# Will this change to a Trainium2 kernel pass its check?

The kernel runs 3 model parts in a row (siglip, confl, internlm) on the 8 cores of one Trainium2 chip. It is written with Tile and Bass and kept as a source tree under src/, which a build step joins into one file. The check builds it, runs it in the instruction-level simulator with the race detector on, and compares the outputs with a reference. The source before the change passes.

## The change

~~~diff
--- a/src/common/consts.py
+++ b/src/common/consts.py
@@ -17,6 +17,7 @@
     v.wait_ge(s.con_pool, 1)
     v.drain()
     v.tensor_copy(a["ident32"][:, :], ident[:, :])
+    v.tensor_reduce(a["parity"][:, :], ident[:, :].rearrange("p (n z) -> p z n", z=2), AX.X, ALU.add)
     v.tensor_reduce(fold[:, :], ident[:, :].rearrange("p (g t) -> p t g", g=4), AX.X, ALU.add)
     v.tensor_copy(selg[:, :].rearrange("p (g t) -> p g t", g=4), ident[0:4, 0:4].unsqueeze(2).broadcast_to([4, 4, 32]))
     src = ident[:, :].rearrange("p (g u i) -> p g u i", g=4, u=2)[:, :, 1, :].unsqueeze(1).broadcast_to([128, 2, 4, 16])
--- a/src/common/own.py
+++ b/src/common/own.py
@@ -5,7 +5,7 @@
 ALU = mybir.AluOpType
 BANK = 5
 BIAS = (0, 1, 4, 5, 6, 7)
-DIRECT = ((3, 4), (2, 3, 4, 5))
+DIRECT = ((0, 3, 4), (0, 2, 3, 4, 5))
 HALVED = (2, 5)
 def place(a, h, k, W):
     return a.f32(BANK + h, W) if k in DIRECT[h] else a["xown"][:, h, 0:W]
--- a/src/common/plan.py
+++ b/src/common/plan.py
@@ -13,7 +13,7 @@
     return out
 def constants():
     yield chain(0, 2176, ("ident", BF, 128, 128), ("sel", BF, 128, 2, 32), ("gsum", F, 128, 128), ("selg", BF, 4, 128),
-                ("perm", BF, 128, 128), ("fold", F, 128, 32), ("ident32", F, 128, 128), ("junk", F, 128, 8), ("ones", F, 128, 1))
+                ("perm", BF, 128, 128), ("fold", F, 128, 32), ("ident32", F, 128, 128), ("junk", F, 128, 8), ("ones", F, 128, 1), ("parity", F, 128, 2))
     yield chain(208352, 208896, ("ones1", F, 1, 128), ("eps", F, 1, 2, 2))
     yield chain(2176, 11072, ("biasA", BF, 128, 9), ("gainA", F, 128, 9), ("vecS", F, 128, 64),
                 ("vecC", F, 128, 64), ("taps", F, 128, 17), ("brow", BF, 4, 8, 288), ("qkvb", F, 128, 6))
@@ -40,14 +40,14 @@
     yield chain(68288, 70336, ("inverse", BF, 128, 3, 128))
     yield chain(67776, 86272, ("it1", F, 128, 256), ("it2", F, 128, 128), ("rot", F, 128, 128), ("prod", F, 128, 256), ("vT", BF, 128, 128),
                 ("vN", BF, 128, 128), ("qI", BF, 128, 128, 2), ("sT", F, 128, 256), ("im", F, 128, 6), ("isum", F, 128, 10),
-                ("iP", F, 128, 2, 128), ("iPb", BF, 128, 2, 128), ("idiag", BF, 128, 2, 128), ("iPT", BF, 128, 128, 2), ("mixI", BF, 128, 2, 128), ("y2o", BF, 128, 256),
+                ("iP", F, 128, 2, 128), ("iPz", BF, 128, 2, 2, 2, 64), ("idiag", BF, 128, 2, 128), ("iPT", BF, 128, 2, 64, 2, 2), ("irm", F, 128, 2, 2), ("mixI", BF, 128, 2, 128), ("y2o", BF, 128, 256),
                 ("rms1", F, 128, 1), ("rms", F, 128, 1), ("rscale", F, 128, 1))
 def weights():
     yield chain(86272, 94464, ("normS", BF, 128, 2, 288), ("normL", BF, 128, 10, 256))
     yield chain(94880, 128480, ("sw_qkv", BF, 128, 3, 9, 144), ("sw_o", BF, 128, 2, 1152), ("sw_up", BF, 128, 9, 538), ("sw_down", BF, 128, 5, 1152))
-    yield chain(94464, 102656, ("v0", BF, 128, 32, 128))
-    yield chain(102656, 110848, ("v1", BF, 128, 32, 128))
-    yield chain(112096, 128480, ("v2", BF, 128, 32, 128), ("v3", BF, 128, 32, 128))
+    yield chain(94464, 102656, ("v0", BF, 128, 16, 2, 128))
+    yield chain(102656, 110848, ("v1", BF, 128, 16, 2, 128))
+    yield chain(112096, 128480, ("v2", BF, 128, 16, 2, 128), ("v3", BF, 128, 16, 2, 128))
     yield chain(128480, 175584, ("cw_f1up", BF, 128, 8, 512), ("cw_f1down", BF, 128, 4, 1024), ("cw_qkv", BF, 128, 3, 8, 128), ("cw_o", BF, 128, 1, 1024),
                 ("cw_pw1", BF, 128, 2, 8, 128), ("cw_pw2", BF, 128, 1, 1024), ("cw_f2up", BF, 128, 8, 512), ("cw_f2down", BF, 128, 4, 1024))
     yield chain(128480, 144864, ("iw_q", BF, 128, 16, 256), ("iw_k", BF, 128, 16, 128), ("iw_v", BF, 128, 16, 128))
--- a/src/common/sems.py
+++ b/src/common/sems.py
@@ -3,7 +3,7 @@
 vec_in1 vec_in2 vec_in3 qk_pe qk_dve qk_act v_pe
 v_act v_dve res_pe h1_act h1_dve vec_in cst_dve vec_pe vec_dve rot_pe rot_dve
 rot_act tab_pe tab_dve norm_in row_in glu_pe glu_act glu_dve cv_pe cv_dve cv_tr
-cv_act sent sent0 il_rms norm_in2 y2_pe y2_act kt_pe kt_act il_pe il_dve il_act il_sq fold_dve il_fold
+cv_act sent sent0 il_rms il_rm il_pt norm_in2 y2_pe y2_act kt_pe kt_act il_pe il_dve il_act il_sq fold_dve il_fold
 fold_pe fold_w fold_k hand_pe y_dve""".split()
 HALVES = ["own_pe", "own_dve", "own_act", "res_in"]
 REMOTE = ["gat0", "gat1", "sct00", "sct01", "sct10", "sct11", "conv", "yout0", "yout1", "yout2", "last", "free", "hello", "rms"]
--- a/src/confl/chain.py
+++ b/src/confl/chain.py
@@ -6,7 +6,7 @@
     own.total(nc, a, s, h, k, W)
     own.update(nc, a, s, h, k, W, factor)
 def handover(nc, a, s, h, k, Ws):
-    v, t, x, y, ps = nc.vector, nc.tensor, a["xown"][:, h, :], a[f"y0_{h}"], a.f32(own.BANK + h, Ws)
+    v, t, x, y, ps, new = nc.vector, nc.tensor, a["xown"][:, h, :], a[f"y0_{h}"], a.f32(own.BANK + h, Ws), a.f32(7, W)
     own.seed(nc, a, s, h, k, Ws)
     own.total(nc, a, s, h, k, Ws)
     v.drain()
@@ -14,10 +14,10 @@
     v.tensor_tensor(y[:, :], ps, x[:, 0:Ws], own.ALU.add).then_inc(s.y_dve, 1)
     t.wait_ge(s.y_dve, h + 1)
     for g, lo, n, src, first in MOVES:
-        t.matmul(ps[32 * g : 32 * g + 32, lo : lo + n], a["ident"][:, 32 * src : 32 * src + 32], y[:, first : first + n], start=True, stop=True, skip_group_check=True)
-    own.epsilon(nc, a, h, k, False).then_inc(s.hand_pe, 1)
+        i = t.matmul(new[32 * g : 32 * g + 32, lo : lo + n], a["ident"][:, 32 * src : 32 * src + 32], y[:, first : first + n], start=True, stop=True, skip_group_check=True)
+    i.then_inc(s.hand_pe, 1)
     v.wait_ge(s.hand_pe, h + 1)
-    v.tensor_copy(x[:, 0:W], ps[:, 0:W])
+    v.tensor_copy(x[:, 0:W], new)
     v.drain()
     own.rows(nc, a, s, h, x[:, 0:W])
 def norm(a, n):
--- a/src/internlm/mix.py
+++ b/src/internlm/mix.py
@@ -20,16 +20,20 @@
 def values(nc, a, s, stream):
     t, n = nc.tensor, B // 2
     t.wait_ge(s.il_dve, 6)
-    t.wait_ge(s.il_act, 3)
+    t.wait_ge(s.il_act, 6)
+    weights = a["iPT"][:, :, :, :, :].rearrange("p g n x z -> p n x z g")
     for half, bank in enumerate(BANKS):
         ps, mine = a.f32(bank, 2 * n), slice(half * n, half * n + n)
         out = ps.rearrange("p (g b) -> p b g", g=2)
         t.matmul(ps.rearrange("p (g b) -> p g b", g=2), a["vN"][:, :], a["idiag"][:, :, mine], start=True, stop=False, skip_group_check=True)
-        for b in range(B)[mine]:
+        for b in range(half * n, half * n + n, 2):
             part, c = divmod(b, plan.VB)
-            if b % plan.KB == 0 and b // plan.KB in plan.VAL:
-                t.wait_ge(*stream.at(plan.VAL[b // plan.KB]))
-            x = t.matmul(out[:, b - half * n, :], a[f"v{part}"][:, c, :], a["iPT"][:, b, :], start=False, stop=b % n == n - 1, skip_group_check=True)
+            if b % plan.KB == 0:
+                for which in (0, 100):
+                    t.wait_ge(*stream.at(plan.VAL[b // plan.KB] + which))
+            for i in range(2):
+                last = b % n == n - 2 and i == 1
+                x = t.matmul(out[:, b % n : b % n + 2, :], a[f"v{part}"][:, c // 2, i, :], weights[:, b // 2, i, :, :], start=False, stop=last, skip_group_check=True)
         x.then_inc(s.il_pe, 1)
         nc.vector.wait_ge(s.il_pe, 10 + half)
         nc.vector.tensor_copy(a["mixI"][:, :, mine], ps.rearrange("p (g b) -> p g b", g=2)).then_inc(s.il_dve, 1)
--- a/src/internlm/plan.py
+++ b/src/internlm/plan.py
@@ -1,5 +1,5 @@
 KEY = range(40, 48)
-VAL = {first: 50 + first for first in range(7)}
+VAL = range(50, 58)
 W = range(60, 66)
 WO = 66
 KB, KQ, VB = 16, 8, 32
@@ -12,11 +12,13 @@
     src = ins["internlm_k_past"].rearrange("(c b) k (q r) e -> c (b k q) (r e)", b=KB, q=KQ)
     for c in chunks:
         stream.load(eng, KEY[c], a["kTc"][:, KB * c : KB * c + KB, :].rearrange("p b e -> p (b e)"), src[c, :, :])
-def values(eng, a, stream, ins, first, end):
-    src = ins["internlm_v_past"].rearrange("b k s e -> s (b k) e")
-    c, lo = divmod(KB * first, VB)
-    n = KB * (end - first)
-    stream.load(eng, VAL[first], a[f"v{c}"][:, lo : lo + n, :], src[:, KB * first : KB * end, :])
+def values(eng, a, stream, ins, chunks):
+    for c in chunks:
+        src = ins["internlm_v_past"][KB * c : KB * c + KB].rearrange("(n z) k (p x) e -> z p (n k) (x e)", z=2, x=2)
+        part, lo = divmod(KB * c, VB)
+        for z in range(2):
+            out = a[f"v{part}"][64 * z : 64 * z + 64, lo // 2 : lo // 2 + KB // 2, :, :].rearrange("p n x e -> p n (x e)")
+            stream.load(eng, VAL[c] + 100 * (1 - z), out, src[z])
 def weights(eng, a, stream, ins):
     for i, n in enumerate("qkv"):
         for t in range(2):
--- a/src/internlm/scores.py
+++ b/src/internlm/scores.py
@@ -58,18 +58,27 @@
     d.drain()
     d.reciprocal(t[:, 6:8], t[:, 4:6])
     d.drain()
-    for g in range(2):
-        x = d.tensor_scalar(a["iPb"][:, g, :], a["iP"][:, g, :], t[:, 6 + g : 7 + g], None, ALU.mult)
+    rm = a["irm"]
+    d.tensor_tensor(rm[:, :, :], t[:, 6:8].unsqueeze(1).broadcast_to([128, 2, 2]), a["parity"][:, :].unsqueeze(2).broadcast_to([128, 2, 2]), ALU.mult).then_inc(s.il_rm, 1)
+    d.drain()
+    sc.wait_ge(s.il_rm, 1)
+    for z in range(2):
+        p = a["iP"][:, :, :].rearrange("b g (p x) -> b g x p", x=2)
+        x = d.tensor_scalar(a["iPz"][:, 0, :, z, :], p[:, 0], rm[:, z, 0:1], None, ALU.mult)
+        y = sc.activation(a["iPz"][:, 1, :, z, :], p[:, 1], ACT.Copy, scale=rm[:, z, 1:2])
     x.then_inc(s.il_dve, 1)
+    y.then_inc(s.il_act, 1)
     d.tensor_scalar(t[:, 8:10], t[:, 2:4], r, None, ALU.mult)
     d.drain()
     for g in range(2):
         d.tensor_scalar(a["idiag"][:, g, :], a["ident"][:, :], t[:, 8 + g : 9 + g], t[:, 6 + g : 7 + g], ALU.mult, ALU.mult)
-    nc.tensor.wait_ge(s.il_dve, 5)
-    pt = a.b16(4, 256)
-    for g in range(2):
-        x = nc.tensor.transpose(pt[:, g * 128 : g * 128 + 128], a["iPb"][:, g, :], a["ident"][:, :])
-    x.then_inc(s.il_pe, 1)
-    d.wait_ge(s.il_pe, 9)
-    d.tensor_copy(a["iPT"][:, :, :], pt.rearrange("p (g b) -> p b g", g=2)).then_inc(s.il_dve, 1)
+    for g, (ready, bank, eng, done) in enumerate(((s.il_dve, 4, d, s.il_dve), (s.il_act, 6, sc, s.il_act))):
+        nc.tensor.wait_ge(ready, 5)
+        pt = a.b16(bank, 256)
+        for x in range(2):
+            i = nc.tensor.transpose(pt[:, x * 128 : x * 128 + 128], a["iPz"][:, g, x, :, :].rearrange("b z p -> b (z p)"), a["ident"][:, :])
+        i.then_inc(s.il_pt, 1)
+        eng.wait_ge(s.il_pt, g + 1)
+        src, out = pt.rearrange("p (x n z) -> p n x z", x=2, z=2), a["iPT"][:, g, :, :, :]
+        (eng.copy if g else eng.tensor_copy)(out, src).then_inc(done, 1)
 
--- a/src/prologue.py
+++ b/src/prologue.py
@@ -38,7 +38,7 @@
 def bulk(nc, a, s, stream, ins, rows, pid):
     wait = lambda sem, n: nc.sync.wait_ge(sem, ARRIVE * n)
     keys = lambda *r: iplan.keys(nc.sync, a, stream, ins, range(*r))
-    values = lambda *r: iplan.values(nc.sync, a, stream, ins, *r)
+    values = lambda *r: iplan.values(nc.sync, a, stream, ins, range(*r))
     wait(s.gat[1], 1)
     splan.load_rest(nc, a, s, stream, ins)
     cplan.load_first(nc, a, stream, ins)
@@ -59,7 +59,7 @@
     wait(s.gat[1], 4)
     cplan.load_gated(nc, a, s, ins, pid)
     iplan.weights(nc.sync, a, stream, ins)
-    values(0, 1)
+    values(2)
     wait(s.sct[1][1], 4)
     keys(6, 7)
     wait(s.gat[1], 5)
@@ -68,15 +68,14 @@
     wait(s.conv, 1)
     cplan.load_last(nc.sync, a, stream, ins, cplan.F2DOWN)
     wait(s.sct[1][1], 5)
+    values(2, 3)
+    wait(s.gat[0], 6)
+    values(3, 4)
+    wait(s.sct[1][1], 6)
+    values(4, 5)
+    wait(s.gat[1], 7)
     iplan.last(nc.sync, a, stream, ins)
-    wait(s.gat[0], 6)
-    values(1, 2)
-    wait(s.sct[1][1], 6)
-    for c in (2, 3, 4):
-        values(c, c + 1)
-    wait(s.gat[1], 7)
-    values(5, 6)
-    values(6, 8)
+    values(5, 8)
 def columns(nc, a, s, vs, vt, vc):
     ps = a.f32(7, vs.w)
     nc.tensor.wait_ge(s.col_act, 1)
--- a/src/schedule.py
+++ b/src/schedule.py
@@ -31,10 +31,12 @@
     warm(nc, a, 5, 4)
     schain.settle(nc, a, s, 0)
     own.launch(nc, a, s, 0, 0, 288)
+    own.save(nc, a, s, 0, 0, 288)
     schain.collect(nc, a, s, 1)
     warm(nc, a, 4, 4)
     schain.settle(nc, a, s, 1)
     own.launch(nc, a, s, 1, 0, 288)
+    own.save(nc, a, s, 1, 0, 288)
     warm(nc, a, 7, 4)
     up_bias = a["vecS"][:, vs.col["b_up"] : vs.col["b_up"] + 4], S("b_up_t")
     sff.up(nc, a, s, stream, 0, up_bias, {})
@@ -54,6 +56,7 @@
     nc.tensor.wait_ge(s.tab_dve, 3)
     key(0)
     nc.tensor.wait_ge(s.up_act, 14)
+    warm(nc, a, 9, 0)
     up1(1, {2: lambda: got(0, 2, 0.5), 3: lambda: go(0, 2, 1)})
     down1(1, {})
     nc.gpsimd.wait_ge(s.sct[1][1], ARRIVE * 3)
@@ -63,6 +66,7 @@
     got(1, 2, 0.5, True)
     go(1, 2, 1)
     nc.tensor.wait_ge(s.kt_act, 4)
+    warm(nc, a, 10, 0)
     cqkv.project(nc, a, s, stream, 0, 4, C1)
     out(1, 2)
     cqkv.rotate(nc, a, s, 0)
@@ -108,6 +112,7 @@
         for c in (5, 6) if h else ():
             key(c)
         keep(h, 4)
+    warm(nc, a, 7, 2)
     up2 = lambda j, h, hooks: ff.up(nc, a, s, stream, h, "f2", 18 + 4 * j, 6, C("b_f2up"), cplan.F2UP, hooks)
     down2 = lambda j, h, hooks, later=None: ff.down(nc, a, s, stream, h, "f2", 18 + 4 * j, (48 + 4 * j, 36 + 4 * j, 12), cplan.F2DOWN, hooks, later)
     for t in range(2):
~~~

## Review

The diff changes DIRECT in src/common/own.py, the tile chains in src/common/plan.py, the handover bank and the value loads. How does own.py place, seed, total and save its tiles, and where do DIRECT and BANK decide a read?

~~~text
$ cat -n src/common/own.py | sed -n '1,80p'
1	from concourse import mybir
2	from src.common import exchange
3	from src.common.exchange import ARRIVE
4	from src.common.rsqrt import rsqrt1
5	ALU = mybir.AluOpType
6	BANK = 5
7	BIAS = (0, 1, 4, 5, 6, 7)
8	DIRECT = ((3, 4), (2, 3, 4, 5))
9	HALVED = (2, 5)
10	def place(a, h, k, W):
11	    return a.f32(BANK + h, W) if k in DIRECT[h] else a["xown"][:, h, 0:W]
12	def ones(a, h, k):
13	    return (a["selh"], a["selgh"]) if k in DIRECT[h] and k in HALVED else (a["sel"], a["selg"])
14	def stat(a, h):
15	    return a.bank[BANK + h][:, 500:502]
16	def epsilon(nc, a, h, k, first):
17	    return nc.tensor.matmul(stat(a, h), a["ones1"][:, :], a["eps"][:, int(k > 0), :], start=first, stop=False, skip_group_check=True)
18	def seed(nc, a, s, h, k, W):
19	    t, ps, direct = nc.tensor, a.f32(BANK + h, W), k in DIRECT[h]
20	    t.wait_ge(s.own_dve[h], 2 * k + 2)
21	    t.wait_ge(s.own_act[h], sum(j < k for j in DIRECT[h]))
22	    if direct:
23	        t.matmul(ps, a["ident32"][:, :], a["xown"][:, h, 0:W], start=True, stop=False, skip_group_check=True)
24	    epsilon(nc, a, h, k, not direct)
25	    t.matmul(ps, ones(a, h, k)[1][:, :], a["brow"][:, BIAS[k], 0:W], start=False, stop=False, skip_group_check=True)
26	def total(nc, a, s, h, k, W):
27	    t, ps, recv, sel = nc.tensor, a.f32(BANK + h, W), a[f"recv{h}"], ones(a, h, k)[0]
28	    for u in range(2):
29	        t.wait_ge(s.sct[h][u], ARRIVE * (k + 1))
30	        for g in range(4):
31	            i = t.matmul(ps[32 * g : 32 * g + 32, :], sel[:, u, :], recv[:, u, g * W : g * W + W], start=False, stop=u == 1, skip_group_check=True)
32	    i.then_inc(s.own_pe[h], 1)
33	def add(nc, a, s, h, k, W, factor):
34	    v, x = nc.vector, a["xown"][:, h, 0:W]
35	    v.drain()
36	    v.wait_ge(s.own_pe[h], 2 * k + 2)
37	    if k not in DIRECT[h]:
38	        v.scalar_tensor_tensor(x, a.f32(BANK + h, W), factor, x, ALU.mult, ALU.add)
39	        v.drain()
40	def update(nc, a, s, h, k, W, factor=1.0):
41	    add(nc, a, s, h, k, W, factor)
42	    rows(nc, a, s, h, place(a, h, k, W))
43	def rows(nc, a, s, h, x):
44	    v, st, mv = nc.vector, a["st"][:, h, :], a["mv"][:, h, :]
45	    v.bn_stats(st, x)
46	    v.drain()
47	    v.bn_aggr(mv, st)
48	    v.drain()
49	    v.scalar_tensor_tensor(mv[:, 1:2], mv[:, 0:1], mv[:, 0:1], mv[:, 1:2], ALU.mult, ALU.add).then_inc(s.own_dve[h], 1)
50	def average(nc, a, s, h, k):
51	    nc.tensor.wait_ge(s.own_dve[h], 2 * k + 3)
52	    nc.tensor.matmul(stat(a, h), a["gsum"][:, :], a["mv"][:, h, :], start=False, stop=True, skip_group_check=True).then_inc(s.own_pe[h], 1)
53	def moments(nc, a, s, h, k):
54	    v, ps, tot = nc.vector, stat(a, h), a["tot"][:, h, :]
55	    v.wait_ge(s.own_pe[h], 2 * k + 3)
56	    v.tensor_scalar(tot[:, 2:3], ps[:, 0:1], ps[:, 0:1], ps[:, 1:2], ALU.mult, ALU.subtract)
57	    return ps[:, 0:1], rsqrt1(v, tot[:, 2:3], a["nw"][:, h, :])
58	def normalize(nc, a, s, h, k, W, gain, bias):
59	    v, xn, tmp = nc.vector, a[f"xn{h}"][:, 0:W], a[f"tmp{h}"][:, 0:W]
60	    mean, r = moments(nc, a, s, h, k)
61	    v.scalar_tensor_tensor(tmp, place(a, h, k, W), mean, gain, ALU.subtract, ALU.mult)
62	    v.drain()
63	    v.scalar_tensor_tensor(xn, tmp, r, bias, ALU.mult, ALU.add)
64	    turn(nc, a, s, h, W)
65	def turn(nc, a, s, h, W):
66	    v, xn, K = nc.vector, a[f"xn{h}"][:, 0:W], W // 32
67	    v.drain()
68	    v.transpose(a[f"hsend{h}"][:, 0:W].rearrange("p (c t) -> p c t", c=K), xn.rearrange("p (q c) -> p c q", c=K)).then_inc(s.own_dve[h], 1)
69	def save(nc, a, s, h, k, W):
70	    nc.scalar.wait_ge(s.own_dve[h], 2 * k + 4)
71	    nc.scalar.copy(a["xown"][:, h, 0:W], place(a, h, k, W)).then_inc(s.own_act[h], 1)
72	def launch(nc, a, s, h, k, W, hold=True):
73	    nc.gpsimd.wait_ge(s.own_dve[h], 2 * k + 4)
74	    exchange.gather(nc, s, a[f"hall{h}"][:, :, 0:W], a[f"hsend{h}"][:, 0:W], s.gat[h])
75	    if hold:
76	        nc.gpsimd.wait_ge(s.gat[h], ARRIVE * (k + 2))
~~~

own.py shows DIRECT places the value in PSUM bank 5+h (line 11), skips the add into xown (line 37), and raises the own_act wait of seed (line 21). How do handover and the other confl chain steps use them?

~~~text
$ cat -n src/confl/chain.py | sed -n '1,60p'
1	from src.common import own
2	from src.confl.config import W
3	MOVES = ((0, 0, 256, 0, 0), (1, 0, 32, 0, 256), (1, 32, 224, 1, 0), (2, 0, 64, 1, 224), (2, 64, 192, 2, 0), (3, 0, 96, 2, 192), (3, 96, 160, 3, 0))
4	def collect(nc, a, s, h, k, factor, seeded=False):
5	    seeded or own.seed(nc, a, s, h, k, W)
6	    own.total(nc, a, s, h, k, W)
7	    own.update(nc, a, s, h, k, W, factor)
8	def handover(nc, a, s, h, k, Ws):
9	    v, t, x, y, ps = nc.vector, nc.tensor, a["xown"][:, h, :], a[f"y0_{h}"], a.f32(own.BANK + h, Ws)
10	    own.seed(nc, a, s, h, k, Ws)
11	    own.total(nc, a, s, h, k, Ws)
12	    v.drain()
13	    v.wait_ge(s.own_pe[h], 2 * k + 2)
14	    v.tensor_tensor(y[:, :], ps, x[:, 0:Ws], own.ALU.add).then_inc(s.y_dve, 1)
15	    t.wait_ge(s.y_dve, h + 1)
16	    for g, lo, n, src, first in MOVES:
17	        t.matmul(ps[32 * g : 32 * g + 32, lo : lo + n], a["ident"][:, 32 * src : 32 * src + 32], y[:, first : first + n], start=True, stop=True, skip_group_check=True)
18	    own.epsilon(nc, a, h, k, False).then_inc(s.hand_pe, 1)
19	    v.wait_ge(s.hand_pe, h + 1)
20	    v.tensor_copy(x[:, 0:W], ps[:, 0:W])
21	    v.drain()
22	    own.rows(nc, a, s, h, x[:, 0:W])
23	def norm(a, n):
24	    return a["normL"][:, 2 * n, :], a["normL"][:, 2 * n + 1, :]
25	def settle(nc, a, s, h, k, n):
26	    own.average(nc, a, s, h, k)
27	    own.normalize(nc, a, s, h, k, W, *norm(a, n))
28	def final(nc, a, s, h, k):
29	    v, x, tmp, (gain, bias) = nc.vector, own.place(a, h, k, W), a[f"tmp{h}"][:, 0:W], norm(a, 4)
30	    mean, r = own.moments(nc, a, s, h, k)
31	    v.scalar_tensor_tensor(tmp, x, mean, gain, own.ALU.subtract, own.ALU.mult)
32	    v.drain()
33	    v.scalar_tensor_tensor(a[f"y1_{h}"][:, :], tmp, r, bias, own.ALU.mult, own.ALU.add).then_inc(s.y_dve, 1)
~~~

The lines read so far do not show where tiles lie in memory. Which offsets does src/common/plan.py give to the chains that take parity, iPz, iPT and irm?

~~~text
$ cat -n src/common/plan.py | sed -n '1,75p'
1	from concourse import mybir
2	BF, F = mybir.dt.bfloat16, mybir.dt.float32
3	SLAB = 208896
4	def chain(o, end, *items):
5	    out = {}
6	    for name, dtype, *shape in items:
7	        n = 4 if dtype == F else 2
8	        for s in shape[1:]:
9	            n *= s
10	        out[name] = (o, shape, dtype)
11	        o += -(-n // 32) * 32
12	    assert o <= end, (items[0][0], o, end)
13	    return out
14	def constants():
15	    yield chain(0, 2176, ("ident", BF, 128, 128), ("sel", BF, 128, 2, 32), ("gsum", F, 128, 128), ("selg", BF, 4, 128),
16	                ("perm", BF, 128, 128), ("fold", F, 128, 32), ("ident32", F, 128, 128), ("junk", F, 128, 8), ("ones", F, 128, 1))
17	    yield chain(208352, 208896, ("ones1", F, 1, 128), ("eps", F, 1, 2, 2))
18	    yield chain(2176, 11072, ("biasA", BF, 128, 9), ("gainA", F, 128, 9), ("vecS", F, 128, 64),
19	                ("vecC", F, 128, 64), ("taps", F, 128, 17), ("brow", BF, 4, 8, 288), ("qkvb", F, 128, 6))
20	def owner():
21	    both = lambda name, dtype, n: ((name + "0", dtype, 128, n), (name + "1", dtype, 128, n))
22	    yield chain(11072, 22528, ("xown", F, 128, 2, 288), *both("xn", BF, 288), *both("tmp", F, 288),
23	                *both("hsend", BF, 288), ("st", F, 128, 2, 6), ("mv", F, 128, 2, 2), ("tot", F, 128, 2, 4), ("nw", F, 128, 2, 8),
24	                *both("y0_", BF, 288), *both("y1_", BF, 256), ("y2", BF, 128, 256),
25	                ("selh", BF, 128, 2, 32), ("selgh", BF, 4, 128))
26	def exchange():
27	    both = lambda name, *shape: ((name + "0", BF, *shape), (name + "1", BF, *shape))
28	    yield chain(22528, 55296, *both("hall", 128, 8, 288), *both("part", 128, 2, 1152), *both("recv", 128, 2, 1152), *both("hid", 128, 5, 256))
29	    yield chain(50176, 55296, ("y2all", BF, 128, 8, 256))
30	    yield chain(31744, 40960, ("h1", BF, 128, 9, 512))
31	    yield chain(50176, 55296, ("x64", BF, 64, 1152))
32	def scratch():
33	    yield chain(55296, 67776, ("qT", BF, 128, 2, 512), ("kT", BF, 128, 2, 512), ("V", BF, 128, 4, 144), ("P", BF, 128, 3, 512),
34	                ("PT", BF, 128, 2, 512), ("mixT", BF, 128, 2, 512), ("sm", F, 128, 4, 4))
35	    yield chain(55296, 67776, ("rowS", BF, 1, 5632))
36	    yield chain(67776, 86272, ("cs", BF, 128, 2, 4, 32), ("cexp", BF, 128, 8, 128), ("cosT", BF, 128, 512), ("sinT", BF, 128, 512),
37	                ("swap", BF, 128, 128), ("diag", BF, 128, 15, 128), ("uT", BF, 128, 526), ("qraw", BF, 128, 512), ("kraw", BF, 128, 512),
38	                ("vraw", BF, 128, 2, 256), ("rt", F, 128, 2, 256), ("sig", F, 128, 2, 256), ("cst", F, 128, 4, 6), ("cmv", F, 128, 4, 2),
39	                ("csq", F, 128, 2, 4), ("ctot", F, 128, 2, 4), ("cstall", F, 128, 8, 8), ("cn", BF, 128, 4, 128))
40	    yield chain(68288, 70336, ("inverse", BF, 128, 3, 128))
41	    yield chain(67776, 86272, ("it1", F, 128, 256), ("it2", F, 128, 128), ("rot", F, 128, 128), ("prod", F, 128, 256), ("vT", BF, 128, 128),
42	                ("vN", BF, 128, 128), ("qI", BF, 128, 128, 2), ("sT", F, 128, 256), ("im", F, 128, 6), ("isum", F, 128, 10),
43	                ("iP", F, 128, 2, 128), ("iPb", BF, 128, 2, 128), ("idiag", BF, 128, 2, 128), ("iPT", BF, 128, 128, 2), ("mixI", BF, 128, 2, 128), ("y2o", BF, 128, 256),
44	                ("rms1", F, 128, 1), ("rms", F, 128, 1), ("rscale", F, 128, 1))
45	def weights():
46	    yield chain(86272, 94464, ("normS", BF, 128, 2, 288), ("normL", BF, 128, 10, 256))
47	    yield chain(94880, 128480, ("sw_qkv", BF, 128, 3, 9, 144), ("sw_o", BF, 128, 2, 1152), ("sw_up", BF, 128, 9, 538), ("sw_down", BF, 128, 5, 1152))
48	    yield chain(94464, 102656, ("v0", BF, 128, 32, 128))
49	    yield chain(102656, 110848, ("v1", BF, 128, 32, 128))
50	    yield chain(112096, 128480, ("v2", BF, 128, 32, 128), ("v3", BF, 128, 32, 128))
51	    yield chain(128480, 175584, ("cw_f1up", BF, 128, 8, 512), ("cw_f1down", BF, 128, 4, 1024), ("cw_qkv", BF, 128, 3, 8, 128), ("cw_o", BF, 128, 1, 1024),
52	                ("cw_pw1", BF, 128, 2, 8, 128), ("cw_pw2", BF, 128, 1, 1024), ("cw_f2up", BF, 128, 8, 512), ("cw_f2down", BF, 128, 4, 1024))
53	    yield chain(128480, 144864, ("iw_q", BF, 128, 16, 256), ("iw_k", BF, 128, 16, 128), ("iw_v", BF, 128, 16, 128))
54	    yield chain(144864, 153056, ("iw_o", BF, 128, 16, 256))
55	    yield chain(175584, SLAB, ("kTc", BF, 128, 128, 128))
56	    yield chain(191968, 208352, ("rowT", BF, 1, 2048), ("sg_qkv", BF, 128, 3, 9, 144))
57	    yield chain(175584, 191968, ("rowC", BF, 1, 4096))
58	def tables():
59	    for part in (constants, owner, exchange, scratch, weights):
60	        yield from part()
~~~

Hazards so far: il_pe loses its transpose increment while mix.py still waits 10+half; il_act counts 5 and 6; bank 7 in handover. Which lines in src/internlm/scores.py stand between the scores, softmax and the transposes, and which engines carry them and write iP?

~~~text
$ cat -n src/internlm/scores.py | sed -n '1,80p'
1	from concourse import mybir
2	from src.common import mlp
3	from src.common.exchange import ARRIVE
4	from src.internlm.config import B, SCALE
5	ALU = mybir.AluOpType
6	ACT = mybir.ActivationFunctionType
7	AX = mybir.AxisListType
8	LATE = 96
9	def cached(nc, a, s, hook):
10	    t, ps = nc.tensor, a.f32(2, 256)
11	    out = ps.rearrange("p (g b) -> p b g", g=2)
12	    for bank in (2, 3):
13	        mlp.free(nc, s, bank)
14	    t.wait_ge(s.il_dve, 2)
15	    for b in range(B):
16	        if b == LATE:
17	            t.wait_ge(s.il_dve, 3)
18	            for g in range(2):
19	                x = t.matmul(fresh(a)[:, g : g + 1], a["prod"][:, g * B : g * B + B], a["ones"][:, 0:1], start=True, stop=True, skip_group_check=True)
20	            x.then_inc(s.il_pe, 1)
21	        x = t.matmul(out[:, b, :], a["kTc"][:, b, :], a["qI"][:, b, :], start=b == 0, stop=b == B - 1, skip_group_check=True)
22	    x.then_inc(s.il_pe, 1)
23	    nc.scalar.wait_ge(s.il_pe, 6)
24	    nc.scalar.copy(a["sT"][:, :], ps).then_inc(s.il_act, 1)
25	    t.wait_ge(s.il_act, 1)
26	    t.transpose(a.b16(6, B), a["vT"][:, :], a["ident"][:, :]).then_inc(s.il_pe, 1)
27	    nc.scalar.wait_ge(s.il_pe, 7)
28	    nc.scalar.copy(a["vN"][:, :], a.b16(6, B)).then_inc(s.il_act, 1)
29	    t.wait_ge(s.il_act, 2)
30	    for g in range(2):
31	        x = t.transpose(a.f32(3, 256)[:, g * 128 : g * 128 + 128], a["sT"][:, g * 128 : g * 128 + 128], a["ident32"][:, :])
32	    x.then_inc(s.il_pe, 1)
33	    hook()
34	def fresh(a):
35	    return a.bank[1][:, 256:258]
36	def softmax(nc, a, s, gap):
37	    v, sc = a.f32(3, 256).rearrange("p (g s) -> p g s", g=2), nc.scalar
38	    d, m, t, r, scale = nc.vector, a["im"], a["isum"], a["rms"][:, 0:1], a["rscale"][:, 0:1]
39	    sn = m[:, 4:6]
40	    d.wait_ge(s.rms, ARRIVE)
41	    d.tensor_scalar(scale, r, SCALE, None, ALU.mult)
42	    d.wait_ge(s.il_pe, 5)
43	    d.tensor_scalar(sn, fresh(a), r, None, ALU.mult)
44	    d.wait_ge(s.il_pe, 8)
45	    d.tensor_reduce(m[:, 0:2], v, AX.X, ALU.max)
46	    d.drain()
47	    d.tensor_tensor(m[:, 0:2], m[:, 0:2], sn, ALU.max)
48	    d.drain()
49	    d.tensor_scalar(m[:, 2:4], m[:, 0:2], scale, -1.0, ALU.mult, ALU.mult).then_inc(s.il_dve, 1)
50	    sc.wait_ge(s.il_dve, 4)
51	    for g in range(2):
52	        sc.activation(a["iP"][:, g, :], v[:, g, :], ACT.Exp, bias=m[:, 2 + g : 3 + g], scale=scale, accum_out=t[:, g : g + 1])
53	        x = sc.activation(t[:, 2 + g : 3 + g], sn[:, g : g + 1], ACT.Exp, bias=m[:, 2 + g : 3 + g], scale=scale)
54	    x.then_inc(s.il_act, 1)
55	    gap()
56	    d.wait_ge(s.il_act, 4)
57	    d.tensor_tensor(t[:, 4:6], t[:, 0:2], t[:, 2:4], ALU.add)
58	    d.drain()
59	    d.reciprocal(t[:, 6:8], t[:, 4:6])
60	    d.drain()
61	    for g in range(2):
62	        x = d.tensor_scalar(a["iPb"][:, g, :], a["iP"][:, g, :], t[:, 6 + g : 7 + g], None, ALU.mult)
63	    x.then_inc(s.il_dve, 1)
64	    d.tensor_scalar(t[:, 8:10], t[:, 2:4], r, None, ALU.mult)
65	    d.drain()
66	    for g in range(2):
67	        d.tensor_scalar(a["idiag"][:, g, :], a["ident"][:, :], t[:, 8 + g : 9 + g], t[:, 6 + g : 7 + g], ALU.mult, ALU.mult)
68	    nc.tensor.wait_ge(s.il_dve, 5)
69	    pt = a.b16(4, 256)
70	    for g in range(2):
71	        x = nc.tensor.transpose(pt[:, g * 128 : g * 128 + 128], a["iPb"][:, g, :], a["ident"][:, :])
72	    x.then_inc(s.il_pe, 1)
73	    d.wait_ge(s.il_pe, 9)
74	    d.tensor_copy(a["iPT"][:, :, :], pt.rearrange("p (g b) -> p b g", g=2)).then_inc(s.il_dve, 1)
~~~

The part of src/internlm/mix.py before and after values is not yet known. Which tiles and banks does it read, and what do its il_pe, il_act and il_dve waits expect after values?

~~~text
$ cat -n src/internlm/mix.py | sed -n '1,80p'
1	from src.common import exchange, mlp, outputs
2	from src.common.exchange import ARRIVE
3	from src.common.warm import warm
4	from src.internlm import plan
5	from src.internlm.config import B
6	BANKS = (7, 4)
7	OUT = 0
8	def residual(nc, a, s):
9	    mlp.free(nc, s, 2)
10	    nc.tensor.wait_ge(s.y_dve, 3)
11	    nc.tensor.matmul(a.f32(2, 256), a["perm"][:, :], a["y1_1"][:, :], start=True, stop=True).then_inc(s.y2_pe, 1)
12	    nc.scalar.wait_ge(s.y2_pe, 1)
13	    nc.scalar.copy(a["y2"][:, :], a.f32(2, 256)).then_inc(s.y2_act, 1)
14	    s.pieces[2] = (s.y2_act, 1)
15	def columns(a):
16	    return a["recv1"][:, 0:1, 0:256]
17	def scatter(nc, a, s):
18	    nc.gpsimd.wait_ge(s.y2_act, 1)
19	    exchange.scatter(nc, s, columns(a), a["y2"][:, :].unsqueeze(1), s.free)
20	def values(nc, a, s, stream):
21	    t, n = nc.tensor, B // 2
22	    t.wait_ge(s.il_dve, 6)
23	    t.wait_ge(s.il_act, 3)
24	    for half, bank in enumerate(BANKS):
25	        ps, mine = a.f32(bank, 2 * n), slice(half * n, half * n + n)
26	        out = ps.rearrange("p (g b) -> p b g", g=2)
27	        t.matmul(ps.rearrange("p (g b) -> p g b", g=2), a["vN"][:, :], a["idiag"][:, :, mine], start=True, stop=False, skip_group_check=True)
28	        for b in range(B)[mine]:
29	            part, c = divmod(b, plan.VB)
30	            if b % plan.KB == 0 and b // plan.KB in plan.VAL:
31	                t.wait_ge(*stream.at(plan.VAL[b // plan.KB]))
32	            x = t.matmul(out[:, b - half * n, :], a[f"v{part}"][:, c, :], a["iPT"][:, b, :], start=False, stop=b % n == n - 1, skip_group_check=True)
33	        x.then_inc(s.il_pe, 1)
34	        nc.vector.wait_ge(s.il_pe, 10 + half)
35	        nc.vector.tensor_copy(a["mixI"][:, :, mine], ps.rearrange("p (g b) -> p g b", g=2)).then_inc(s.il_dve, 1)
36	def gather(nc, a, s):
37	    nc.gpsimd.wait_ge(s.il_dve, 8)
38	    exchange.gather(nc, s, a["hall0"][:, :, 0:256], a["mixI"][:, :, :].rearrange("p g b -> p (g b)"), s.gat[0])
39	def project(nc, a, s, stream, arrived):
40	    t, ps = nc.tensor, a.f32(OUT, 256)
41	    t.wait_ge(*stream.at(plan.WO))
42	    t.wait_ge(s.free, ARRIVE)
43	    t.matmul(ps, a["ident"][:, :], columns(a)[:, 0, :], start=True, stop=False, skip_group_check=True)
44	    warm(nc, a, 10, 1)
45	    t.wait_ge(s.gat[0], ARRIVE * arrived)
46	    for k in range(16):
47	        r, g = divmod(k, 2)
48	        x = t.matmul(ps, a["hall0"][:, r, g * 128 : g * 128 + 128], a["iw_o"][:, k, :], start=False, stop=k == 15, skip_group_check=True)
49	    x.then_inc(s.il_pe, 1)
50	    nc.vector.wait_ge(s.il_pe, 12)
51	    nc.vector.tensor_copy(a["y2o"][:, :], ps).then_inc(s.il_dve, 1)
52	    nc.gpsimd.wait_ge(s.il_dve, 9)
53	    outputs.send_columns(nc, s, a["y2all"], a["y2o"][:, :], s.last)
~~~

mix.py line 34 waits il_pe 10 and 11, while the diff moves the transpose increment of scores.py line 72 to il_pt. Where are all il_pe increments and waits?

~~~text
$ grep -rnE 'il_pe\b' src
src/internlm/mix.py:33:        x.then_inc(s.il_pe, 1)
src/internlm/mix.py:34:        nc.vector.wait_ge(s.il_pe, 10 + half)
src/internlm/mix.py:49:    x.then_inc(s.il_pe, 1)
src/internlm/mix.py:50:    nc.vector.wait_ge(s.il_pe, 12)
src/internlm/spread.py:19:    nc.tensor.matmul(a.f32(BANK, 1), a["gsum"][:, :], a["mv"][:, 1, 0:1], start=True, stop=True).then_inc(s.il_pe, 1)
src/internlm/spread.py:22:    v.wait_ge(s.il_pe, 1)
src/internlm/scores.py:20:            x.then_inc(s.il_pe, 1)
src/internlm/scores.py:22:    x.then_inc(s.il_pe, 1)
src/internlm/scores.py:23:    nc.scalar.wait_ge(s.il_pe, 6)
src/internlm/scores.py:26:    t.transpose(a.b16(6, B), a["vT"][:, :], a["ident"][:, :]).then_inc(s.il_pe, 1)
src/internlm/scores.py:27:    nc.scalar.wait_ge(s.il_pe, 7)
src/internlm/scores.py:32:    x.then_inc(s.il_pe, 1)
src/internlm/scores.py:42:    d.wait_ge(s.il_pe, 5)
src/internlm/scores.py:44:    d.wait_ge(s.il_pe, 8)
src/internlm/scores.py:72:    x.then_inc(s.il_pe, 1)
src/internlm/scores.py:73:    d.wait_ge(s.il_pe, 9)
src/internlm/qkv.py:32:        m and x.then_inc(s.il_pe, 1)
src/internlm/qkv.py:33:    nc.scalar.wait_ge(s.il_pe, 4)
src/internlm/qkv.py:47:    v.wait_ge(s.il_pe, 2)
src/internlm/qkv.py:49:    v.wait_ge(s.il_pe, 3)
src/common/sems.py:6:cv_act sent sent0 il_rms norm_in2 y2_pe y2_act kt_pe kt_act il_pe il_dve il_act il_sq fold_dve il_fold
~~~

src/internlm/qkv.py line 32 increments il_pe inside a loop under the condition m. How many increments does that loop yield, and what do il_act and il_dve receive there?

~~~text
$ cat -n src/internlm/qkv.py | sed -n '1,75p'
1	from concourse import mybir
2	from src.common import tokens
3	from src.common.exchange import ARRIVE
4	from src.internlm import plan
5	from src.internlm.config import B, K
6	ALU = mybir.AluOpType
7	OUT = ((0, 0), (0, B), (1, 0), (7, 0))
8	HALF = (slice(0, 64), slice(64, 128))
9	def fold(nc, a, s, stream, gains, t):
10	    v = nc.vector
11	    for i in range(3):
12	        v.wait_ge(*stream.at(plan.W[2 * i + t]))
13	    t and v.drain()
14	    for part in (a["iw_q"], a["iw_k"], a["iw_v"]):
15	        for c in range(K):
16	            w, g = part[:, c, :], gains[:, c : c + 1]
17	            if t:
18	                x = v.scalar_tensor_tensor(w, part[:, K + c, :], g, w, ALU.mult, ALU.add)
19	            else:
20	                x = v.tensor_scalar(w, w, g, None, ALU.mult)
21	    x.then_inc(s.il_fold, 1)
22	def project(nc, a, s, arrived):
23	    t = nc.tensor
24	    t.wait_ge(s.il_fold, 2)
25	    t.wait_ge(s.kt_act, 16)
26	    t.wait_ge(s.gat[1], ARRIVE * arrived)
27	    for m, (bank, lo) in enumerate(OUT):
28	        part, first = ((a["iw_q"], 0), (a["iw_q"], B), (a["iw_k"], 0), (a["iw_v"], 0))[m]
29	        for c in range(K):
30	            w = part[:, c, first : first + B]
31	            x = t.matmul(a.bank[bank][:, lo : lo + B], w, tokens.tile(a["hall1"], c, 1), start=c == 0, stop=c == K - 1)
32	        m and x.then_inc(s.il_pe, 1)
33	    nc.scalar.wait_ge(s.il_pe, 4)
34	    nc.scalar.copy(a["vT"][:, :], a.f32(7, B)).then_inc(s.il_act, 1)
35	def angles(nc, a):
36	    nc.vector.tensor_scalar(a["taps"][HALF[1], 16:17], a["taps"][HALF[1], 16:17], -1.0, None, ALU.mult)
37	def turn(nc, a, ps, tmp, out):
38	    v, cos, sin = nc.vector, a["taps"][:, 15:16], a["taps"][:, 16:17]
39	    for z in range(2):
40	        v.tensor_scalar(tmp[HALF[z], :], ps[HALF[1 - z], :], sin[HALF[1 - z], :], None, ALU.mult)
41	    v.drain()
42	    return v.scalar_tensor_tensor(out, ps, cos, tmp, ALU.mult, ALU.add)
43	def rotate(nc, a, s):
44	    v = nc.vector
45	    q = a["qI"][:, :, :].rearrange("p b g -> p g b")
46	    by_group = lambda t: t.rearrange("p (g b) -> p g b", g=2)
47	    v.wait_ge(s.il_pe, 2)
48	    turn(nc, a, by_group(a.f32(0, 2 * B)), by_group(a["it1"][:, :]), q).then_inc(s.il_dve, 1)
49	    v.wait_ge(s.il_pe, 3)
50	    turn(nc, a, a.f32(1, B), a["it2"][:, 0:B], a["rot"][:, :])
51	    v.drain()
52	    k = a["rot"][:, :].unsqueeze(1).broadcast_to([128, 2, B])
53	    v.tensor_tensor(by_group(a["prod"][:, :]), q, k, ALU.mult).then_inc(s.il_dve, 1)
~~~

il_pe counts 1 (spread.py 19), 3 (qkv.py 32), 4 (scores.py 20, 22, 26, 32), so 8 before values. The two increments of mix.py 33 then reach 10, short of the 11 awaited at line 34. The il_act wait rises to 6 in mix.py and to 5 in scores.py. Which lines in src raise or await il_act or il_dve?

~~~text
$ grep -rnE 'il_(act|dve)\b' src
src/internlm/mix.py:22:    t.wait_ge(s.il_dve, 6)
src/internlm/mix.py:23:    t.wait_ge(s.il_act, 3)
src/internlm/mix.py:35:        nc.vector.tensor_copy(a["mixI"][:, :, mine], ps.rearrange("p (g b) -> p g b", g=2)).then_inc(s.il_dve, 1)
src/internlm/mix.py:37:    nc.gpsimd.wait_ge(s.il_dve, 8)
src/internlm/mix.py:51:    nc.vector.tensor_copy(a["y2o"][:, :], ps).then_inc(s.il_dve, 1)
src/internlm/mix.py:52:    nc.gpsimd.wait_ge(s.il_dve, 9)
src/internlm/spread.py:10:    v.transpose(a["hsend1"][:, 0:256].rearrange("p (c t) -> p c t", c=8), y.rearrange("p (q c) -> p c q", c=8)).then_inc(s.il_dve, 1)
src/internlm/spread.py:13:    nc.gpsimd.wait_ge(s.il_dve, 1)
src/internlm/scores.py:14:    t.wait_ge(s.il_dve, 2)
src/internlm/scores.py:17:            t.wait_ge(s.il_dve, 3)
src/internlm/scores.py:24:    nc.scalar.copy(a["sT"][:, :], ps).then_inc(s.il_act, 1)
src/internlm/scores.py:25:    t.wait_ge(s.il_act, 1)
src/internlm/scores.py:28:    nc.scalar.copy(a["vN"][:, :], a.b16(6, B)).then_inc(s.il_act, 1)
src/internlm/scores.py:29:    t.wait_ge(s.il_act, 2)
src/internlm/scores.py:49:    d.tensor_scalar(m[:, 2:4], m[:, 0:2], scale, -1.0, ALU.mult, ALU.mult).then_inc(s.il_dve, 1)
src/internlm/scores.py:50:    sc.wait_ge(s.il_dve, 4)
src/internlm/scores.py:54:    x.then_inc(s.il_act, 1)
src/internlm/scores.py:56:    d.wait_ge(s.il_act, 4)
src/internlm/scores.py:63:    x.then_inc(s.il_dve, 1)
src/internlm/scores.py:68:    nc.tensor.wait_ge(s.il_dve, 5)
src/internlm/scores.py:74:    d.tensor_copy(a["iPT"][:, :, :], pt.rearrange("p (g b) -> p b g", g=2)).then_inc(s.il_dve, 1)
src/internlm/qkv.py:34:    nc.scalar.copy(a["vT"][:, :], a.f32(7, B)).then_inc(s.il_act, 1)
src/internlm/qkv.py:48:    turn(nc, a, by_group(a.f32(0, 2 * B)), by_group(a["it1"][:, :]), q).then_inc(s.il_dve, 1)
src/internlm/qkv.py:53:    v.tensor_tensor(by_group(a["prod"][:, :]), q, k, ALU.mult).then_inc(s.il_dve, 1)
src/common/sems.py:6:cv_act sent sent0 il_rms norm_in2 y2_pe y2_act kt_pe kt_act il_pe il_dve il_act il_sq fold_dve il_fold
~~~

The lines read so far do not show where src/schedule.py issues values, gather and project after softmax. In which order does it issue values, gather and project, and which arrived count does project await?

~~~text
$ cat -n src/schedule.py | sed -n '156,200p'
156	    norms = nc.dram_tensor("norms", [10, 1024], BF)
157	    done = {(s.fin, 1): [full[0][:, :]], (s.fin1, 1): [full[2][:, :]], (s.fin3, 1): [full[1][:, :]], (s.fin2, 1): a.listed(None, range(8)) + [norms[:, :]]}
158	    with tc.tile_critical(name="layers", done=done):
159	        pid = prologue.first(nc, a, s, stream, ins, vs, vc, vt, norms[:, :])
160	        start.run(nc, a, s, stream, a["vecS"][:, vs.col["b_q"] :], lambda: prologue.first_columns(nc, a, s, vs), lambda: prologue.columns(nc, a, s, vs, vt, vc),
161	                  lambda: prologue.small(nc, a, s, stream, ins))
162	        prologue.bulk(nc, a, s, stream, ins, norms[:, :], pid)
163	        blocks(nc, a, s, stream, vs, vc, full)
164	        tail(nc, a, s, full)
165	        mix.values(nc, a, s, stream)
166	        mix.gather(nc, a, s)
167	        own.rows(nc, a, s, 0, own.place(a, 0, 5, 256))
168	        own.average(nc, a, s, 0, 5)
169	        chain.final(nc, a, s, 0, 5)
170	        nc.gpsimd.wait_ge(s.y_dve, 4)
171	        outputs.send(nc, s, s.yout2, (full[1], a["y1_0"][:, :], 0))
172	        outputs.arrived(nc.scalar, s.yout2, 1)
173	        nc.scalar.nop().then_inc(s.fin3, 1)
174	        mix.project(nc, a, s, stream, 7)
175	        outputs.arrived(nc.sync, s.yout0, 2)
176	        nc.sync.nop().then_inc(s.fin, 1)
177	        nc.gpsimd.wait_ge(s.sent, 16 * (1 + 24 + 15 + 2))
178	        nc.gpsimd.wait_ge(s.sent0, outputs.ENGINES.bit_count() * 5)
179	        nc.gpsimd.wait_ge(s.hello, 16)
180	        outputs.arrived(nc.gpsimd, s.last, 1)
181	        nc.gpsimd.nop().then_inc(s.fin2, 1)
182	    for i in (0, 2, 1):
183	        outputs.store(nc.sync, rows[i], full[i], pid < 1)
184	    nc.sync.dma_start(out=outs[2][:, :], in_=a["y2all"][:, :, :].rearrange("p q w -> p (q w)"), cond=pid < 1)
~~~

project (mix.py 45) waits gat[0], whose last gather waits il_dve 8. With k=0 direct, seed reads xown on the tensor engine. Who writes xown, and who waits res_in?

~~~text
$ grep -rnE 'xown|res_in|own_dve|own_act' src
src/common/plan.py:22:    yield chain(11072, 22528, ("xown", F, 128, 2, 288), *both("xn", BF, 288), *both("tmp", F, 288),
src/common/own.py:11:    return a.f32(BANK + h, W) if k in DIRECT[h] else a["xown"][:, h, 0:W]
src/common/own.py:20:    t.wait_ge(s.own_dve[h], 2 * k + 2)
src/common/own.py:21:    t.wait_ge(s.own_act[h], sum(j < k for j in DIRECT[h]))
src/common/own.py:23:        t.matmul(ps, a["ident32"][:, :], a["xown"][:, h, 0:W], start=True, stop=False, skip_group_check=True)
src/common/own.py:34:    v, x = nc.vector, a["xown"][:, h, 0:W]
src/common/own.py:49:    v.scalar_tensor_tensor(mv[:, 1:2], mv[:, 0:1], mv[:, 0:1], mv[:, 1:2], ALU.mult, ALU.add).then_inc(s.own_dve[h], 1)
src/common/own.py:51:    nc.tensor.wait_ge(s.own_dve[h], 2 * k + 3)
src/common/own.py:68:    v.transpose(a[f"hsend{h}"][:, 0:W].rearrange("p (c t) -> p c t", c=K), xn.rearrange("p (q c) -> p c q", c=K)).then_inc(s.own_dve[h], 1)
src/common/own.py:70:    nc.scalar.wait_ge(s.own_dve[h], 2 * k + 4)
src/common/own.py:71:    nc.scalar.copy(a["xown"][:, h, 0:W], place(a, h, k, W)).then_inc(s.own_act[h], 1)
src/common/own.py:73:    nc.gpsimd.wait_ge(s.own_dve[h], 2 * k + 4)
src/common/sems.py:8:HALVES = ["own_pe", "own_dve", "own_act", "res_in"]
src/confl/chain.py:9:    v, t, x, y, ps = nc.vector, nc.tensor, a["xown"][:, h, :], a[f"y0_{h}"], a.f32(own.BANK + h, Ws)
src/siglip/qkv.py:45:            t.wait_ge(s.own_dve[1], 2)
src/siglip/entry.py:8:        nc.scalar.dma_start(out=a["x64"][16 * t : 16 * t + 16, :], in_=src).then_inc(s.res_in[t // 2], 16)
src/siglip/entry.py:11:    nc.tensor.wait_ge(s.res_in[h], 32)
src/siglip/entry.py:26:        nc.vector.tensor_copy(a["xown"][:, h, 0:W], a.f32(h, W))
~~~

entry.py line 26 writes xown on the vector engine. With il_pe at 8 before values, how does the changed kernel end?

## Verdict

1. The change pairs batches in the value product, holds k=0 in PSUM, moves the handover to bank 7 and signals the transposes of scores.py on il_pt instead of il_pe.
2. Before, il_pe ran 1 (spread.py 19), plus 3 (qkv.py 32), plus 4 (scores.py 20, 22, 26, 32), plus 1 (scores.py 72): 9. The halves in mix.py 33 made 10 and 11, as line 34 awaits.
3. Now it is 8 before values, and the halves make 9 and 10. The vector engine passes 10 after the second half and stops at 11. One mixI copy brings il_dve from 6 to 7; gather awaits 8 (mix.py 37). The next il_pe increment is mix.py 49, behind the gat[0] wait of line 45, which likely needs that gather. The src grep showed no other increment. This decides the outcome.
4. il_act closes: qkv.py 34, scores.py 24, 28, 54 give 4, then 5 and 6.
5. k=0: xown is written in entry.py 26; own.py 21 waits for save before k=1.
6. Bank 7: average (own.py 51) waits for rows, issued after the x copy. Seed's epsilon stays in bank 5+h.
7. Memory: parity ends at 2144 of 2176; the internlm chain ends at 77728 of 86272.

Forecast: deadlock.

## The check

~~~text
tile_stack_siglip_confl_internlm.py: 41 modules, 1606 lines
E   concourse.bass_interp.DeadlockException: Deadlock detected!
Core 3 deadlocked waiting for Sem165 (il_dve), sem=7 is_ge 8 in I-4420
Core 3 deadlocked waiting for Sem97 (barrier_Pool_Activation_PE_DVE_SP_release), sem=0 is_ge 1 in I-5680: ACT EventSemaphore wait:S[barrier_Pool_Activation_PE_DVE_SP_release]>=1  update:S[barrier_Pool_Activation_PE_DVE_SP_release]--1 layer=timed_kernel
Core 3 deadlocked waiting for Sem177 (own_dve0), sem=12 is_ge 13 in I-4427
Core 3 deadlocked waiting for Sem164 (il_pe), sem=10 is_ge 11 in I-4418
Core 3 deadlocked waiting for Sem121 (fin2), sem=0 is_ge 1 in I-5442:  SP DMACopy no_sync_deps=[I-5441] wait:S[fin2]>=1 out=[dt.bfloat16@out_2_set:R[SP_tmp_5607][[2048, 128], [1, 2048]], R64[SP_bcreg1_lo:SP_bcreg1_hi]] in=[dt.bfloat16@timed_kernel/y2all_139_set:[[2048, 128], [1, 2048]], R64[SP_bcreg1_lo:SP_bcreg1_hi]] queue=qSPDynamicHW mode=Copy oob_is_err=False cce_op=AluOpType.bypass single_packet=False ant_dge_precooked=True  update:S[DMAHW3_88]+=16 layer=timed_kernel
(cores stuck: [0, 1, 2, 3, 4, 5, 6, 7]; every core's waits and its program are in check.log)
1 failed
~~~

## Finding the cause

The run deadlocked: il_pe stands at 10 against 11 and il_dve at 7 against 8, as counted from the printed lines. Do waits lowered by one in mix.py let the kernel finish?

The change to src/internlm/scores.py replaced the transposes' il_pe increment with increments of il_pt, so il_pe is 8 before values: 1 in spread.py line 19, 3 in qkv.py line 32, 4 in scores.py. The two halves in mix.values give 9 and 10, yet the vector waits there still ask for 10 and 11. The first mixI copy runs late and brings il_dve to 7; the second waits for ever. mix.gather then stays at il_dve 8 on gpsimd, and own.rows, behind the stuck vector wait, leaves own_dve0 at 12. The wait for 12 in mix.project is too high by one as well.

~~~diff
--- a/src/internlm/mix.py
+++ b/src/internlm/mix.py
@@ -35,7 +35,7 @@
                 last = b % n == n - 2 and i == 1
                 x = t.matmul(out[:, b % n : b % n + 2, :], a[f"v{part}"][:, c // 2, i, :], weights[:, b // 2, i, :, :], start=False, stop=last, skip_group_check=True)
         x.then_inc(s.il_pe, 1)
-        nc.vector.wait_ge(s.il_pe, 10 + half)
+        nc.vector.wait_ge(s.il_pe, 9 + half)
         nc.vector.tensor_copy(a["mixI"][:, :, mine], ps.rearrange("p (g b) -> p g b", g=2)).then_inc(s.il_dve, 1)
 def gather(nc, a, s):
     nc.gpsimd.wait_ge(s.il_dve, 8)
@@ -51,7 +51,7 @@
         r, g = divmod(k, 2)
         x = t.matmul(ps, a["hall0"][:, r, g * 128 : g * 128 + 128], a["iw_o"][:, k, :], start=False, stop=k == 15, skip_group_check=True)
     x.then_inc(s.il_pe, 1)
-    nc.vector.wait_ge(s.il_pe, 12)
+    nc.vector.wait_ge(s.il_pe, 11)
     nc.vector.tensor_copy(a["y2o"][:, :], ps).then_inc(s.il_dve, 1)
     nc.gpsimd.wait_ge(s.il_dve, 9)
     outputs.send_columns(nc, s, a["y2all"], a["y2o"][:, :], s.last)
~~~

The check likely passes: each half is copied after its own increment at 9 and 10, il_dve reaches 8, the gather is sent, and the projection is copied at 11. The semaphore supply and the value loads already got through the build and up to the stop.

~~~text
tile_stack_siglip_confl_internlm.py: 41 modules, 1606 lines
Relative error of output 0 in the simulator: 3.650e-03
Relative error of output 1 in the simulator: 4.978e-03
Relative error of output 2 in the simulator: 6.309e-03
1 passed
~~~

The fix was run again with one part left out at a time (lines of the changed kernel):
- src/internlm/mix.py:38: needed; without it: E   concourse.bass_interp.DeadlockException: Deadlock detected!
- src/internlm/mix.py:54: needed; without it: E   concourse.bass_interp.DeadlockException: Deadlock detected!

## Why

The change to src/internlm/scores.py moved the signal of the softmax transposes (line 72) from il_pe to il_pt, but the waits in src/internlm/mix.py still counted it. Before mix.values, il_pe therefore stood at 8 instead of 9: 1 from spread.py, 3 from qkv.py, 4 from scores.py. The two halves raised it to 10, while the vector engine's second wait asked for 11. The run stopped with il_pe at 10 against 11 and il_dve at 7 against 8, the latter being the wait of mix.gather. With the waits lowered to 9 + half and 11, the check passed; leaving out either edit gave a deadlock again.

In the source before the change and in the version that passed, the waits on il_pe in mix.py equalled the increments up to the awaited one; in the failing kernel they stood one higher.

Read before the verdict: src/common/own.py:1-80, src/confl/chain.py:1-60, src/common/plan.py:1-75, src/internlm/scores.py:1-80, src/internlm/mix.py:1-80, src/internlm/qkv.py:1-75, src/schedule.py:156-200.
